# Will this change to a Trainium2 kernel pass its check?

The kernel runs 3 model parts in a row (ditxl, bertb, codegen350) on the 8 cores of one Trainium2 chip. It is written with Tile and Bass and kept as a source tree under src/, which a build step joins into one file. The check builds it, runs it in the instruction-level simulator with the race detector on, and compares the outputs with a reference. The source before the change passes.

## The change

~~~diff
--- a/src/common/attn.py
+++ b/src/common/attn.py
@@ -96,7 +96,7 @@
     dve.reciprocal(a.rec[:], o[:, :, a.e : a.e + 1]).then_inc(s.at_mix, 1)
     dve.wait_ge(s.at_mix, a.b["mix"] + 2 * h + 1)
     dve.tensor_mul(a.mix[:, :, a.e * h : a.e * h + a.e], o[:, :, : a.e], a.rec[:].to_broadcast([128, n, a.e])).then_inc(s.at_mix, 1)
-def second_half(k, a, late={}):
+def second_half(k, a, extra={}):
     n = a.n
     row(k, a, 0, 1)
     empty_row(k, a, 0, 1, k.act)
@@ -105,6 +105,7 @@
         maximum(k, a, 1, i)
         t_tile(k, a, 0, i)
         exp(k, a, 0, i)
+        extra.get(i, lambda: None)()
         if i:
             pv(k, a, 0, i - 1)
     row(k, a, 1, 0)
@@ -119,7 +120,6 @@
             pv(k, a, 1, i - 1)
         else:
             finish(k, a, 0)
-        late.get(i, lambda: None)()
     pv(k, a, 1, n - 1)
     finish(k, a, 1)
 
--- a/src/ditxl/heads.py
+++ b/src/ditxl/heads.py
@@ -1,12 +1,11 @@
 from src.common import attn
-from src.common.warm import warm
 from src.ditxl import config as c
 from src.ditxl import columns, mod, qkv
 def heads(k):
     t = k.t
     zero = dict(pe=0, max=0, row=0, exp=0, pv=0, mix=0)
     return attn.Heads(c.NT, c.E, c.AUG, c.SCALE, (0, 2, 6), (4, 5), (t.d_qT0, t.d_qT1), (t.d_kT0, t.d_kT1), t.d_vA, t.d_pT, t.d_nmax, t.d_rec, t.d_mix, zero)
-def run(k, late):
+def run(k):
     a, s, pe = heads(k), k.s, k.pe
     tile = lambda i: (attn.s_tile(k, a, 0, i), attn.maximum(k, a, 0, i))
     bank = a.o_banks[1]
@@ -18,25 +17,17 @@
     qkv.empty_turn(k, k.act, 0, 1), qkv.empty_turn(k, k.act, 1, 1)
     pe.wait_ge(s.qt_dve, 1)
     tile(0)
-    pe.wait_ge(s.co_dve, 1)
-    qkv.v(k, 0)
     pe.wait_ge(s.qt_act, 2)
     tile(1)
     pe.wait_ge(s.qt_act, 3)
     tile(2)
+    pe.wait_ge(s.co_dve, 1)
+    qkv.v(k, 0)
+    tile(3), tile(4), tile(5)
     qkv.v(k, 1)
-    tile(3)
-    pe.wait_ge(s.qv_act, 2)
-    mod.second_sums(k, bank)
-    mod.second_rest(k, bank)
-    warm(k, a.o_banks[0], 1)
-    tile(4)
-    columns.second_biases(k)
-    mod.second_rows(k, bank)
-    tile(5)
-    warm(k, a.o_banks[0], 2)
     attn.row(k, a, 0, 0)
     attn.empty_row(k, a, 0, 0, k.act)
-    warm(k, a.o_banks[0], 3)
-    attn.second_half(k, a, late)
+    pe.wait_ge(s.qv_act, 2)
+    attn.second_half(k, a, {
+        0: lambda: mod.second_sums(k, bank), 1: lambda: (mod.second_rest(k, bank), columns.second_biases(k)), 3: lambda: mod.second_rows(k, bank)})
 
--- a/src/ditxl/oproj.py
+++ b/src/ditxl/oproj.py
@@ -18,7 +18,7 @@
     ps = k.bank(TURN[u], dt=BF)[:, : c.KC * c.L].rearrange("p (f l) -> p f l", l=c.L)
     pe.wait_ge((s.x_mix0, s.x_mix1)[u], exchange.RECV)
     if u == 0:
-        pe.wait_ge(s.own_dve, 2)
+        pe.wait_ge(s.bc_dve, 1)
     for f in range(c.KC):
         last = pe.transpose(ps[:, f, :], mr[:, 128 * f : 128 * f + 128], t.ident[: c.L, : c.L])
     last.then_inc(s.op_pe, 1)
--- a/src/schedule.py
+++ b/src/schedule.py
@@ -28,15 +28,15 @@
     ln1.ln1(k, lambda: first_vectors(k), lambda: mod.first_total(k, 7))
     mod.apply_first(k)
 def ditxl(k):
-    heads.run(k, {1: lambda: mod.second_total(k, 4), 2: lambda: own.own_rows(k, 4), 3: lambda: bqkv.columns(k, 4)})
+    heads.run(k)
     oproj.send_mix(k)
-    k.pe.wait_ge(k.s.bc_dve, 1)
+    mod.second_total(k, 4)
+    own.own_rows(k, 4)
+    bqkv.columns(k, 4)
+    oproj.project(k, 0), oproj.ln2_start(k, 0), oproj.ln2_end(k, 0), oproj.send_h2(k, 0)
+    oproj.project(k, 1)
     keys.turns(k, 0, (1, 2, 3))
     keys.turned(k, k.pe, 3)
-    oproj.project(k, 0), oproj.ln2_start(k, 0), oproj.ln2_end(k, 0), oproj.send_h2(k, 0)
-    oproj.project(k, 1)
-    keys.turns(k, 3, (1, 2, 3))
-    keys.turned(k, k.pe, 6)
     up.up(k, 0)
     oproj.ln2_start(k, 1)
     up.up(k, 1)
@@ -62,17 +62,17 @@
     up.late(k, 4, 2)
     boproj.ln_start(k)
     k.pe.wait_ge(k.s.up_act, 8)
-    keys.turns(k, 6, (3,))
+    keys.turns(k, 3, (3,))
     boproj.ln_end(k)
     k.act.preload_act_table(ACT.Gelu_apprx_tanh)
     up.gelu(k, 1, 3, 1), up.gelu(k, 1, 4, 2)
-    keys.turned(k, k.pe, 7)
+    keys.turned(k, k.pe, 4)
     ff.up(k), ff.residual(k)
     k.act.preload_act_table_set("natural_log_exp_and_others")
-    keys.turns(k, 7, (6,))
+    keys.turns(k, 4, (6, 7))
     ff.down(k)
     rot.ranks(k), rot.masks(k)
-    keys.turned(k, k.pe, 8)
+    keys.turned(k, k.pe, 6)
     ff.ln_start(k)
     down.down(k, 1, 0, 2)
     ff.ln_end(k)
@@ -82,7 +82,8 @@
     down.down(k, 1, 3, 7)
     rot.rotation(k, 5)
     k.pe.wait_ge(k.s.bd_act, 5)
-    keys.turns(k, 8, (6,))
+    k.pe.wait_ge(k.s.ro_act, 1)
+    keys.turns(k, 6, (6, 7, 0))
     keys.turned(k, k.pe, 9)
     down.residual(k, 1)
 def codegen350(k):
~~~

## Review

From the top of src/schedule.py: which waits and key turns stand around ditxl?

~~~text
$ cat -n src/schedule.py | sed -n '1,80p'
1	from concourse import mybir
2	from src.bertb import ff, qkv as bqkv
3	from src.bertb import heads as bheads
4	from src.bertb import oproj as boproj
5	from src.bertb import out as bout
6	from src.codegen350 import ff as cff
7	from src.codegen350 import keys, rot, scores
8	from src.codegen350 import qkv as cqkv
9	from src import stream_order as stream
10	from src.codegen350.load import COUNTS
11	from src.plan import FIRST, LOADED, SECOND, SUM
12	from src.common import exchange, setup
13	from src.common.warm import warm
14	from src.ditxl import columns, down, heads, ln1, load, mod, oproj, out, own, qkv, up
15	BF, ACT = mybir.dt.bfloat16, mybir.ActivationFunctionType
16	def first_vectors(k):
17	    mod.silu(k)
18	    load.short_rows(k)
19	    columns.first_biases(k, 6)
20	    mod.first(k, 7)
21	def start(k):
22	    k.act.preload_act_table_set("exp_and_others")
23	    setup.constants(k)
24	    load.early(k)
25	    qkv.fixed(k)
26	    mod.cond(k, 7)
27	    k.act.preload_act_table_set("natural_log_exp_and_others")
28	    ln1.ln1(k, lambda: first_vectors(k), lambda: mod.first_total(k, 7))
29	    mod.apply_first(k)
30	def ditxl(k):
31	    heads.run(k, {1: lambda: mod.second_total(k, 4), 2: lambda: own.own_rows(k, 4), 3: lambda: bqkv.columns(k, 4)})
32	    oproj.send_mix(k)
33	    k.pe.wait_ge(k.s.bc_dve, 1)
34	    keys.turns(k, 0, (1, 2, 3))
35	    keys.turned(k, k.pe, 3)
36	    oproj.project(k, 0), oproj.ln2_start(k, 0), oproj.ln2_end(k, 0), oproj.send_h2(k, 0)
37	    oproj.project(k, 1)
38	    keys.turns(k, 3, (1, 2, 3))
39	    keys.turned(k, k.pe, 6)
40	    up.up(k, 0)
41	    oproj.ln2_start(k, 1)
42	    up.up(k, 1)
43	    oproj.ln2_end(k, 1)
44	    k.act.preload_act_table(ACT.Gelu_apprx_tanh)
45	    up.up(k, 2)
46	    bqkv.fixed(k)
47	    down.residual(k, 0)
48	    down.down(k, 0, 0, 6)
49	    oproj.send_h2(k, 1)
50	    down.down(k, 0, 6, 9)
51	    down.total(k, 0, 0), bqkv.hand_over(k, 0)
52	    down.total(k, 0, 1), bqkv.hand_over(k, 1)
53	    for m in range(3):
54	        up.late(k, m, m + 1), up.gelu(k, 1, m, m + 1)
55	    k.act.preload_act_table_set("natural_log_exp_and_others")
56	def bertb(k):
57	    bqkv.products(k), bqkv.empty(k)
58	    bheads.run(k, lambda: (down.total(k, 0, 2), boproj.residual(k)))
59	    boproj.send_mix(k, 8)
60	    up.late(k, 3, 1)
61	    boproj.project(k)
62	    up.late(k, 4, 2)
63	    boproj.ln_start(k)
64	    k.pe.wait_ge(k.s.up_act, 8)
65	    keys.turns(k, 6, (3,))
66	    boproj.ln_end(k)
67	    k.act.preload_act_table(ACT.Gelu_apprx_tanh)
68	    up.gelu(k, 1, 3, 1), up.gelu(k, 1, 4, 2)
69	    keys.turned(k, k.pe, 7)
70	    ff.up(k), ff.residual(k)
71	    k.act.preload_act_table_set("natural_log_exp_and_others")
72	    keys.turns(k, 7, (6,))
73	    ff.down(k)
74	    rot.ranks(k), rot.masks(k)
75	    keys.turned(k, k.pe, 8)
76	    ff.ln_start(k)
77	    down.down(k, 1, 0, 2)
78	    ff.ln_end(k)
79	    down.down(k, 1, 2, 3)
80	    cqkv.hand_over(k)
~~~

In the changed lines of src/schedule.py, key turns number 3, 3, 1, 1, 1 in the old code and 3, 1, 2, 3 in the new. How does keys.turns count, and what does it wait on?

~~~text
$ cat -n src/codegen350/keys.py | sed -n '1,80p'
1	from src.common.kernel import BF
2	from src.common.stream import RING
3	from src.codegen350 import config as c
4	GROUPS = c.B // c.GROUP
5	def tile(k, b):
6	    t = k.t
7	    return (t.c_k0, t.c_k1, t.c_k2, t.c_k3)[b // c.PIECE], b % c.PIECE
8	def key_t(k, b):
9	    v, i = tile(k, b)
10	    return v[:, i, :]
11	ORDER = (6, 7, 8, 9, 10, 11, 0, 1, 2, 3, 4, 5)
12	def turn(k, r, bank):
13	    s, pe, engine = k.s, k.pe, (k.act, k.dve)[r % 2]
14	    first = c.GROUP * ORDER[r]
15	    v, i = tile(k, first)
16	    if i == 0:
17	        n = c.KEYS[first // c.PIECE]
18	        pe.wait_ge(k.ring[n % RING], 16 * (n // RING + 1))
19	    ps = k.bank(bank, dt=BF)
20	    for b in range(c.GROUP):
21	        last = pe.transpose(ps[:, 128 * b : 128 * b + 128], v[:, i + b, :], k.t.ident[:])
22	    last.then_inc(s.ck_pe, 1)
23	    engine.wait_ge(s.ck_pe, r + 1)
24	    out, src = v[:, i : i + c.GROUP, :], ps.rearrange("p (b n) -> p b n", n=128)
25	    if engine is k.act:
26	        engine.copy(out, src).then_inc(s.ck_act, 1)
27	    else:
28	        engine.tensor_copy(out, src).then_inc(s.ck_dve, 1)
29	def turns(k, first, banks):
30	    for i, bank in enumerate(banks):
31	        turn(k, first + i, bank)
32	def turned(k, engine, n):
33	    engine.wait_ge(k.s.ck_act, (n + 1) // 2)
34	    engine.wait_ge(k.s.ck_dve, n // 2)
~~~

What does the end of src/schedule.py run after line 80, where the last key turns and their readers stand?

~~~text
$ cat -n src/schedule.py | sed -n '80,140p'
80	    cqkv.hand_over(k)
81	    out.rows(k, 0)
82	    down.down(k, 1, 3, 7)
83	    rot.rotation(k, 5)
84	    k.pe.wait_ge(k.s.bd_act, 5)
85	    keys.turns(k, 8, (6,))
86	    keys.turned(k, k.pe, 9)
87	    down.residual(k, 1)
88	def codegen350(k):
89	    cqkv.ln_start(k)
90	    down.down(k, 1, 7, 9)
91	    cqkv.ln_end(k)
92	    k.pe.wait_ge(k.s.cl_act, 2)
93	    k.pe.wait_ge(k.s.dn_dve, 18)
94	    keys.turns(k, 9, (6, 7, 3))
95	    k.pe.wait_ge(k.s.cr_dve, rot.ROT)
96	    k.pe.wait_ge(k.s.ro_act, 2)
97	    cqkv.products(k)
98	    keys.turned(k, k.pe, 12)
99	    k.pe.wait_ge(k.s.cq_dve, 4)
100	    scores.scores(k)
101	    for p in range(3):
102	        down.total(k, 1, p)
103	    out.rows(k, 1)
104	def codegen350_end(k):
105	    scores.maximum(k)
106	    k.pe.wait_ge(k.s.ro_act, 4)
107	    bout.rows(k)
108	    cff.up(k)
109	    scores.exps(k)
110	    k.pe.wait_ge(k.s.br_act, 1)
111	    scores.values(k)
112	    cff.gelu(k)
113	    cff.share(k)
114	def program(k):
115	    tc, nc, s, t = k.tc, k.nc, k.s, k.t
116	    k.y0, k.y1 = nc.dram_tensor("y0_rows", [768, 1152], BF), nc.dram_tensor("y1_rows", [384, 768], BF)
117	    def store(*pairs):
118	        for arm in tc.SwitchCoreId([mybir.EngineType.SP], n=128):
119	            if arm.logical % 8 == 0:
120	                for out, src in pairs:
121	                    nc.sync.dma_start(out, src)
122	    used = lambda names: [v[:] for n, v in vars(t).items() if n in names]
123	    first = {(s.enda, 1): used(FIRST) + [k.psum[:]], (s.got0, 1): [k.y0[:, :]]}
124	    for n, tensors in LOADED.items():
125	        first[getattr(s, n), COUNTS[n]] = used(tensors)
126	    with tc.tile_critical(name="layers", done=first):
127	        stream.stream(k)
128	        start(k)
129	        ditxl(k)
130	        bertb(k)
131	        codegen350(k)
132	        k.dve.wait_ge(s.ro_act, 4)
133	        k.dve.wait_ge(s.ck_act, 6)
134	        k.dve.memset(t.c_nm[:], 0.0).then_inc(s.enda, 1)
135	        exchange.wait_rank0(k.sp, [s.x_y0_0, s.x_y0_1], 2, s.sent0, s.own0)
136	        k.sp.nop().then_inc(s.got0, 1)
137	    store((k.outs[0][:, :], k.y0[:, :]))
138	    with tc.tile_critical(name="codegen350", done={(s.end, 1): used(SECOND) + [k.psum[:]], (s.got1, 1): [k.y1[:, :]]}):
139	        codegen350_end(k)
140	        k.dve.memset(t.c_nm[:], 0.0).then_inc(s.end, 1)
~~~

keys.turn waits on the stream ring for a piece's first group, writes a PSUM bank on pe, and copies back on act for even turns, dve for odd; before pe's writes, no wait inside keys.py guards the bank. The end of schedule.py keeps turns(9, (6, 7, 3)) behind cl_act 2 and dn_dve 18. What do the attention helpers wait on, and which banks carry s and o?

~~~text
$ cat -n src/common/attn.py | sed -n '1,80p'
1	from src.common.kernel import ACT, ALU, AX
2	class Heads:
3	    def __init__(self, n, e, aug, scale, slots, o_banks, qT, kT, vA, pT, nmax, rec, mix, base):
4	        self.n, self.e, self.aug, self.scale, self.slots, self.o_banks = n, e, aug, scale, slots, o_banks
5	        self.qT, self.kT, self.vA, self.pT, self.nmax, self.rec, self.mix = qT, kT, vA, pT, nmax, rec, mix
6	        self.b = base
7	def slot(k, a, r):
8	    return k.bank(a.slots[r % 3], 2 if a.n > 4 else 1)
9	def spans(a):
10	    return [(x, min(512, 128 * a.n - x)) for x in range(0, 128 * a.n, 512)]
11	def s_tile(k, a, h, i):
12	    s, pe, n, b = k.s, k.pe, a.n, a.b
13	    if h == 0 and i >= 3:
14	        pe.wait_ge(s.at_max, b["max"] + i - 2)
15	    elif h == 1 and i == 0:
16	        pe.wait_ge(s.at_max, b["max"] + n - 1)
17	    elif h == 1 and i == 1:
18	        pe.wait_ge(s.at_row, b["row"] + 1 + (n > 4))
19	    elif h == 1:
20	        pe.wait_ge(s.at_exp, b["exp"] + i - 1)
21	    r = i if h == 0 else n + 1 + 2 * i
22	    ps = slot(k, a, r)
23	    for x, w in spans(a):
24	        last = pe.matmul(ps[:, x : x + w], a.qT[h][:, 128 * i : 128 * i + 128], a.kT[h][:, x : x + w], start=True, stop=True)
25	    last.then_inc(s.at_pe, 1)
26	def maximum(k, a, h, i):
27	    s, dve, n = k.s, k.dve, a.n
28	    r = i if h == 0 else n + 1 + 2 * i
29	    dve.wait_ge(s.at_pe, a.b["pe"] + seen(a, r))
30	    dve.reduce_max(a.nmax[:, h * n + i : h * n + i + 1], slot(k, a, r)[:, : 128 * n], axis=AX.X, negate=True).then_inc(s.at_max, 1)
31	def parts(a):
32	    return (0, 4, a.n) if a.n > 4 else (0, 0, a.n)
33	def row(k, a, h, p):
34	    s, pe, n, b = k.s, k.pe, a.n, a.b
35	    r = n if h == 0 else 3 * n + 1
36	    first, last = parts(a)[p : p + 2]
37	    if p == 0 and h == 0:
38	        pe.wait_ge(s.at_max, b["max"] + n - 2)
39	    elif p == 0:
40	        pe.wait_ge(s.at_exp, b["exp"] + n - 1)
41	    if first == last:
42	        return
43	    pe.wait_ge(s.at_max, b["max"] + n * h + last)
44	    ps = slot(k, a, r)
45	    for i in range(first, last):
46	        mm = pe.matmul(ps[a.aug : a.aug + 1, 128 * i : 128 * i + 128], a.nmax[:, h * n + i : h * n + i + 1], k.t.ident[:], start=True, stop=True)
47	    mm.then_inc(s.at_pe, 1)
48	def empty_row(k, a, h, p, engine):
49	    n = a.n
50	    r = n if h == 0 else 3 * n + 1
51	    first, last = (128 * x for x in parts(a)[p : p + 2])
52	    if first == last:
53	        return
54	    engine.wait_ge(k.s.at_pe, a.b["pe"] + seen(a, r) - 1 + (p == 1))
55	    out, ps = a.qT[h][a.aug : a.aug + 1, first:last], slot(k, a, r)[a.aug : a.aug + 1, first:last]
56	    done = engine.copy(out, ps) if engine is k.act else engine.tensor_copy(out, ps)
57	    done.then_inc(k.s.at_row, 1)
58	def seen(a, r):
59	    more = a.n > 4
60	    return r + 1 + more * ((r >= a.n) + (r >= 3 * a.n + 1))
61	def t_tile(k, a, h, i):
62	    s, pe, n, b = k.s, k.pe, a.n, a.b
63	    if i == 0:
64	        pe.wait_ge(s.at_row, b["row"] + (h + 1) * (1 + (n > 4)))
65	    if h == 0:
66	        pe.wait_ge(s.at_max, b["max"] + n + i)
67	    elif i == 1:
68	        pe.wait_ge(s.at_exp, b["exp"] + n)
69	    elif i >= 3:
70	        pe.wait_ge(s.at_exp, b["exp"] + n + i - 2)
71	    r = n + 2 + 2 * i if h == 0 else 3 * n + 2 + i
72	    ps = slot(k, a, r)
73	    for x, w in spans(a):
74	        last = pe.matmul(ps[:, x : x + w], a.kT[h][:, 128 * i : 128 * i + 128], a.qT[h][:, x : x + w], start=True, stop=True)
75	    last.then_inc(s.at_pe, 1)
76	def exp(k, a, h, i):
77	    s, act, n = k.s, k.act, a.n
78	    r = n + 2 + 2 * i if h == 0 else 3 * n + 2 + i
79	    act.wait_ge(s.at_pe, a.b["pe"] + seen(a, r))
80	    act.activation(a.pT[:, h, i, :], slot(k, a, r)[:, : 128 * n], ACT.Exp, scale=a.scale).then_inc(s.at_exp, 1)
~~~

The score tiles for n above 4 take two banks each at slots 0, 2 and 6 and the output banks are 4 and 5; waits on at_max, at_row and at_exp guard them. What do pv and finish wait on, and at which point of second_half did late run?

~~~text
$ cat -n src/common/attn.py | sed -n '81,130p'
81	def pv(k, a, h, i):
82	    s, pe, n = k.s, k.pe, a.n
83	    pe.wait_ge(s.at_exp, a.b["exp"] + h * n + i + 1)
84	    w = a.e + 1
85	    o = k.bank(a.o_banks[h])
86	    for j in range(n):
87	        last = pe.matmul(o[:, w * j : w * j + w], a.pT[:, h, i, 128 * j : 128 * j + 128], a.vA[:, i, h, :w], start=i == 0 and j == 0, stop=i == n - 1, skip_group_check=True)
88	    if i == n - 1:
89	        last.then_inc(s.at_pv, 1)
90	def finish(k, a, h):
91	    s, dve, n, w = k.s, k.dve, a.n, a.e + 1
92	    o = k.bank(a.o_banks[h])[:, : n * w].rearrange("p (j w) -> p j w", w=w)
93	    dve.wait_ge(s.at_pv, a.b["pv"] + h + 1)
94	    if h == 1:
95	        dve.wait_ge(s.at_mix, a.b["mix"] + 2)
96	    dve.reciprocal(a.rec[:], o[:, :, a.e : a.e + 1]).then_inc(s.at_mix, 1)
97	    dve.wait_ge(s.at_mix, a.b["mix"] + 2 * h + 1)
98	    dve.tensor_mul(a.mix[:, :, a.e * h : a.e * h + a.e], o[:, :, : a.e], a.rec[:].to_broadcast([128, n, a.e])).then_inc(s.at_mix, 1)
99	def second_half(k, a, late={}):
100	    n = a.n
101	    row(k, a, 0, 1)
102	    empty_row(k, a, 0, 1, k.act)
103	    for i in range(n):
104	        s_tile(k, a, 1, i)
105	        maximum(k, a, 1, i)
106	        t_tile(k, a, 0, i)
107	        exp(k, a, 0, i)
108	        if i:
109	            pv(k, a, 0, i - 1)
110	    row(k, a, 1, 0)
111	    empty_row(k, a, 1, 0, k.dve)
112	    pv(k, a, 0, n - 1)
113	    row(k, a, 1, 1)
114	    empty_row(k, a, 1, 1, k.dve)
115	    for i in range(n):
116	        t_tile(k, a, 1, i)
117	        exp(k, a, 1, i)
118	        if i:
119	            pv(k, a, 1, i - 1)
120	        else:
121	            finish(k, a, 0)
122	        late.get(i, lambda: None)()
123	    pv(k, a, 1, n - 1)
124	    finish(k, a, 1)
~~~

What do mod.sums, rest, rows and total read, write, wait on and increment?

~~~text
$ cat -n src/ditxl/mod.py | sed -n '1,80p'
1	from src.common import exchange
2	from src.common.kernel import ACT, ALU, BF
3	from src.common.setup import IDENT
4	from src.common.stream import RING
5	from src.ditxl import config as c
6	def cond(k, bank):
7	    t, s = k.t, k.s
8	    k.pe.wait_ge(s.su_pool, IDENT)
9	    k.pe.wait_ge(s.rows_m, 32)
10	    ps = k.bank(bank, dt=BF)[:, :2]
11	    k.pe.transpose(ps, t.d_cond[:], t.ident[:2, :2]).then_inc(s.md_pe, 1)
12	    k.dve.wait_ge(s.md_pe, 1)
13	    k.dve.tensor_copy(t.d_cc[:], ps).then_inc(s.md_dve, 1)
14	    k.act.wait_ge(s.md_dve, 1)
15	    k.act.activation(t.d_th[:], t.d_cc[:], ACT.Tanh, scale=0.5).then_inc(s.md_act, 1)
16	    k.dve.wait_ge(s.md_dve, 1)
17	    k.dve.tensor_scalar(t.d_half[:], t.d_cc[:], 0.5, None, ALU.mult).then_inc(s.md_dve, 1)
18	def silu(k):
19	    t, s = k.t, k.s
20	    k.dve.wait_ge(s.md_dve, 2)
21	    k.dve.wait_ge(s.md_act, 1)
22	    k.dve.scalar_tensor_tensor(t.d_silu[:], t.d_th[:], 1.0, t.d_half[:], ALU.add, ALU.mult).then_inc(s.md_dve, 1)
23	def sums(k, ps, w, blocks, load):
24	    t, s, pe = k.t, k.s, k.pe
25	    pe.wait_ge(k.ring[load % RING], 16 * (load // RING + 1))
26	    pe.wait_ge(s.md_dve, 3)
27	    for b in blocks:
28	        pe.matmul(ps[:, b : b + 1], w[:, 128 * b : 128 * b + 128], t.d_silu[:, 0:1], start=b == 0, stop=False, skip_group_check=True)
29	def rest(k, ps, w, n, load, mine, pe_at):
30	    t, s, pe, dve = k.t, k.s, k.pe, k.dve
31	    pe.wait_ge(k.ring[load % RING], 16 * (load // RING + 1))
32	    for b in range(n):
33	        last = pe.matmul(ps[:, b : b + 1], w[:, 128 * b : 128 * b + 128], t.d_silu[:16, 1:2], start=False, stop=True, skip_group_check=True)
34	    last.then_inc(s.md_pe, 1)
35	    dve.wait_ge(s.md_pe, pe_at + 1)
36	    dve.tensor_copy(mine[:], ps[:, :n]).then_inc(s.md_dve, 1)
37	def rows(k, ps, n, mine, out, pe_at, dve_at):
38	    t, s, pe, dve = k.t, k.s, k.pe, k.dve
39	    pe.wait_ge(s.md_dve, dve_at + 1)
40	    pe.wait_ge(s.su_pool, IDENT + 1)
41	    pe.matmul(ps[:n, :128], mine[:], t.ident_f[:], start=True, stop=True).then_inc(s.md_pe, 1)
42	    dve.wait_ge(s.md_pe, pe_at + 2)
43	    dve.tensor_copy(out[:], ps[:n, :128]).then_inc(s.md_dve, 1)
44	    k.pool.wait_ge(s.md_dve, dve_at + 2)
45	def total(k, bank, n, every, sem, dve_at):
46	    t, s, pe = k.t, k.s, k.pe
47	    pe.wait_ge(sem, exchange.RECV)
48	    pe.wait_ge(s.md_dve, dve_at + 2)
49	    for r in range(8):
50	        last = pe.matmul(k.bank(bank)[:, :n], every[:, r, :], t.ident_f[:n, :n], start=r == 0, stop=r == 7)
51	    last.then_inc(s.md_pe, 1)
52	def first(k, bank):
53	    t, ps = k.t, k.bank(bank)
54	    sums(k, ps, t.d_wm1, range(c.M1), c.WM1)
55	    rest(k, ps, t.d_wm1b, c.M1, c.WM1 + 1, t.d_m1, 1)
56	    rows(k, ps, c.M1, t.d_m1, t.d_m1r, 1, 3)
57	    exchange.gather(k, t.d_m1a[:], t.d_m1r[:], k.s.x_m1, "R b f -> S b R f")
58	def first_total(k, bank):
59	    t, s, dve = k.t, k.s, k.dve
60	    total(k, bank, c.M1, t.d_m1a, s.x_m1, 3)
61	    ps = k.bank(bank)
62	    dve.wait_ge(s.md_pe, 4)
63	    dve.wait_ge(s.b1_dve, 1)
64	    dve.tensor_add(t.d_sh1[:], ps[:, 0:9], t.d_b1[:, 0:9]).then_inc(s.md_dve, 1)
65	    dve.tensor_add(t.d_sc1[:], ps[:, 9:18], t.d_b1[:, 9:18]).then_inc(s.md_dve, 1)
66	def apply_first(k):
67	    t, s, dve, act = k.t, k.s, k.dve, k.act
68	    dve.wait_ge(s.md_dve, 7)
69	    dve.wait_ge(s.ln_ev, c.NT)
70	    act.wait_ge(s.md_dve, 7)
71	    act.wait_ge(s.ln_ev, c.NT)
72	    for j in range(c.KC):
73	        sc, sh = t.d_sc1[:, j : j + 1], t.d_sh1[:, j : j + 1]
74	        if j % 3 == 2:
75	            act.activation(t.d_hT[:, j, :], t.d_xT[:, j, :], ACT.Identity, bias=sh, scale=sc).then_inc(s.md_ha, 1)
76	        else:
77	            dve.tensor_scalar(t.d_hT[:, j, :], t.d_xT[:, j, :], sc, sh, ALU.mult, ALU.add).then_inc(s.md_h, 1)
78	def second_sums(k, bank):
79	    sums(k, k.bank(bank), k.t.d_wm2, range(c.M2), c.WM2)
80	def second_rest(k, bank):
~~~

The diff hands bank a.o_banks[1] to second_sums, second_rest and second_rows; pv of head 1 writes it later, and its own wait is on at_exp. What do oproj.send_mix, project, ln2_start, ln2_end and send_h2 wait on, and which banks do they take?

~~~text
$ cat -n src/ditxl/oproj.py | sed -n '1,80p'
1	from src.common import exchange
2	from src.common.kernel import ALU, BF
3	from src.common.norm_t import Norm, affine, center, copies, mean_pe, scaled, variance
4	from src.common.stream import RING
5	from src.ditxl import config as c
6	PE, DVE, ACT = 6, 15, 6
7	TURN = (0, 4)
8	GROUP = ((1, 2, 3), (5, 0, 4))
9	STATS = ((6, 7), (5, 0))
10	def send_mix(k):
11	    t, s = k.t, k.s
12	    k.pool.wait_ge(s.at_mix, 4)
13	    for u, h in enumerate(c.HALVES):
14	        exchange.scatter(k, t.d_mr[:, u], t.d_mix[64 * h : 64 * h + 64], (s.x_mix0, s.x_mix1)[u], "R (S a) j f -> S (a j) R f")
15	def project(k, u):
16	    t, s, pe, dve = k.t, k.s, k.pe, k.dve
17	    mr = t.d_mr[:, u].rearrange("p r f -> p (r f)")
18	    ps = k.bank(TURN[u], dt=BF)[:, : c.KC * c.L].rearrange("p (f l) -> p f l", l=c.L)
19	    pe.wait_ge((s.x_mix0, s.x_mix1)[u], exchange.RECV)
20	    if u == 0:
21	        pe.wait_ge(s.own_dve, 2)
22	    for f in range(c.KC):
23	        last = pe.transpose(ps[:, f, :], mr[:, 128 * f : 128 * f + 128], t.ident[: c.L, : c.L])
24	    last.then_inc(s.op_pe, 1)
25	    dve.wait_ge(s.op_pe, PE * u + 1)
26	    dve.tensor_tensor(t.d_mT[:, u], ps, t.d_cols[:, c.B_V : c.B_V + 9].unsqueeze(2).to_broadcast([128, c.KC, c.L]), ALU.add).then_inc(s.op_dve, 1)
27	    pe.wait_ge(s.op_dve, DVE * u + 1)
28	    if u == 0:
29	        for i in (c.WO, c.WO + 1):
30	            pe.wait_ge(k.ring[i % RING], 16 * (i // RING + 1))
31	    for g in range(3):
32	        out = k.bank(GROUP[u][g])
33	        for m in range(3):
34	            f = 3 * g + m
35	            for j in range(c.KC):
36	                last = pe.matmul(out[:, c.L * m : c.L * m + c.L], t.d_wo[:, j, 128 * f : 128 * f + 128], t.d_mT[:, u, j, :], start=j == 0, stop=j == c.KC - 1)
37	        last.then_inc(s.op_pe, 1)
38	        dve.wait_ge(s.op_pe, PE * u + 2 + g)
39	        for m in range(3):
40	            f = 3 * g + m
41	            last = dve.scalar_tensor_tensor(t.d_r[:, u, f, :], out[:, c.L * m : c.L * m + c.L], t.d_mod[:, 0, f : f + 1], t.d_xb[:, u, f, :], ALU.mult, ALU.add)
42	        last.then_inc(s.op_dve, 1)
43	def ln2(k, u):
44	    t, s = k.t, k.s
45	    base = {"pe": PE * u + 4, "dve": DVE * u + 1, "act": ACT * u}
46	    return Norm(t.d_r[:, u], t.d_rb[:, u], t.d_c[:, u], t.d_sq[:, u], t.d_rstd[:, u], t.d_t[:, u], t.eps6[:], c.D, STATS[u], (s.op_pe, s.op_dve, s.op_act), base)
47	def ln2_start(k, u):
48	    m = ln2(k, u)
49	    copies(k, m, 3), mean_pe(k, m, 3), center(k, m, 3)
50	def ln2_end(k, u):
51	    m, t = ln2(k, u), k.t
52	    variance(k, m, 3), scaled(k, m, 3), affine(k, m, 3, t.d_h2[:, u], t.d_mod[:, 2, :], t.d_mod[:, 1, :])
53	def send_h2(k, u):
54	    t, s = k.t, k.s
55	    for p in range(c.PIECES):
56	        k.pool.wait_ge(s.op_dve, DVE * u + 6 + 3 * p + 3)
57	        if p and u == 0:
58	            k.pool.wait_ge(s.sent_h2, exchange.SENT * p)
59	        f = slice(3 * p, 3 * p + 3)
60	        exchange.gather(k, (t.d_h2a0, t.d_h2a1)[u][:, :, f, :], t.d_h2[:, u, f, :], getattr(s, f"x_h2_{u}{p}"), "R p k l -> S p R k l", sent=s.sent_h2)
~~~

Which banks do ditxl.qkv.tokens, turn, empty_turn and v use, and what do they wait on?

~~~text
$ cat -n src/ditxl/qkv.py | sed -n '1,80p'
1	from src.common.kernel import ACT, ALU
2	from src.common.stream import RING
3	from src.ditxl import config as c
4	TILE_BANK = (6, 7, 0, 1, 2, 3)
5	V_BANK = (4, 5)
6	TURN_BANK = ((6, 0), (2, 6))
7	def fixed(k):
8	    t, s, pool = k.t, k.s, k.pool
9	    todo = [(t.d_vA[:, :, :, c.E : c.E + 1], 1.0)] + [(v[64:128, :], 0.0) for v in (t.d_qT0, t.d_kT0, t.d_qT1, t.d_kT1)]
10	    todo += [(v[c.AUG : c.AUG + 1, :], 1.0) for v in (t.d_kT0, t.d_kT1)]
11	    pool.wait_ge(s.su_pool, 9)
12	    for i, (out, value) in enumerate(todo):
13	        pool.wait_ge(s.su_fix, i)
14	        pool.memset(out, value).then_inc(s.su_fix, 1)
15	FIXED = 7
16	def tokens(k):
17	    t, s, pe = k.t, k.s, k.pe
18	    pe.wait_ge(s.w_q, 16)
19	    pe.wait_ge(k.ring[c.WK % RING], 16 * (c.WK // RING + 1))
20	    for j in range(c.KC):
21	        pe.wait_ge((s.md_h, s.md_h, s.md_ha)[j % 3], (2 * (j // 3) + 1, 2 * (j // 3) + 2, j // 3 + 1)[j % 3])
22	        for n in range(c.NT):
23	            last = pe.matmul(k.bank(TILE_BANK[n])[:, :288], t.d_hT[:, j, 128 * n : 128 * n + 128], t.d_wqkv[:, 0:2, j, :], start=j == 0, stop=j == c.KC - 1)
24	            if j == c.KC - 1:
25	                last.then_inc(s.qk_pe, 1)
26	    for n in range(c.NT):
27	        engine, done = ((k.act, s.qk_act), (k.dve, s.qk_dve))[n % 2]
28	        engine.wait_ge(s.qk_pe, n + 1)
29	        src = k.bank(TILE_BANK[n])[:, :288]
30	        (engine.copy(t.d_qk[:, n, :], src) if engine is k.act else engine.tensor_copy(t.d_qk[:, n, :], src)).then_inc(done, 1)
31	def v(k, u):
32	    t, s, pe, act = k.t, k.s, k.pe, k.act
33	    if u == 0:
34	        pe.wait_ge(s.w_v, 16)
35	    ps = k.bank(V_BANK[u])
36	    for i in range(3):
37	        for j in range(c.KC):
38	            n = 128 * (3 * u + i)
39	            last = pe.matmul(ps[:, 144 * i : 144 * i + 144], t.d_hT[:, j, n : n + 128], t.d_wqkv[:, 2, j, :], start=j == 0, stop=j == c.KC - 1)
40	    last.then_inc(s.qv_pe, 1)
41	    act.wait_ge(s.qv_pe, u + 1)
42	    act.copy(t.d_vA[:, 3 * u : 3 * u + 3, :, : c.E], ps[:, :432].rearrange("p (i h e) -> p i h e", i=3, h=2)).then_inc(s.qv_act, 1)
43	def turn(k, h):
44	    t, s, pe = k.t, k.s, k.pe
45	    pe.wait_ge(s.qk_act, 3)
46	    pe.wait_ge(s.qk_dve, 3)
47	    for i in range(2):
48	        if (h, i) == (1, 1):
49	            pe.wait_ge(s.qt_act, 1)
50	        ps = k.bank(TURN_BANK[h][i], 2)
51	        for n in range(c.NT):
52	            at = 144 * i + c.E * h
53	            last = pe.matmul(ps[: c.E, 128 * n : 128 * n + 128], t.d_qk[:, n, at : at + c.E], t.ident[:], start=True, stop=True)
54	        last.then_inc(s.qt_pe, 1)
55	def empty_turn(k, engine, i, h):
56	    t, s = k.t, k.s
57	    out = ((t.d_qT0, t.d_qT1), (t.d_kT0, t.d_kT1))[i][h][: c.E, :]
58	    at = (c.B_Q, c.B_K)[i] + h
59	    ps, bias = k.bank(TURN_BANK[h][i], 2)[: c.E, : c.T], t.d_cols[: c.E, at : at + 1]
60	    engine.wait_ge(s.co_dve, 1)
61	    engine.wait_ge(s.su_fix, FIXED)
62	    engine.wait_ge(s.qt_pe, 2 * h + i + 1)
63	    if engine is k.act:
64	        engine.activation(out, ps, ACT.Identity, bias=bias).then_inc(s.qt_act, 1)
65	    else:
66	        engine.tensor_scalar(out, ps, bias, None, ALU.add).then_inc(s.qt_dve, 1)
~~~

Bank 5, which v(1) fills, is read by act's copy up to qv_act 2. Hazards to settle: banks 1-3 of project and the first key turns, bank reuse by turns 3 to 8, bank 0 in turn 8, and second_rows against pv of head 1. Which banks do ff.up, residual, down and ln_start use?

~~~text
$ cat -n src/bertb/ff.py | sed -n '1,63p'
1	from src.common.kernel import ACT, ALU
2	from src.common.norm_t import Norm, affine, center, copies, mean_pe, scaled, variance
3	from src.common.stream import RING
4	from src.bertb import config as c
5	UP, DOWN, STATS = (3, 0, 1), (4, 5), (6, 7)
6	PER = c.HC // 3
7	def up(k):
8	    t, s, pe, act = k.t, k.s, k.pe, k.act
9	    pe.wait_ge(s.rows_u, 16)
10	    at = lambda q, i: k.bank(UP[q])[:, c.L * i : c.L * i + c.L]
11	    for q in range(3):
12	        if q == 2:
13	            pe.wait_ge(s.up_act, 9)
14	        for i in range(PER):
15	            m = PER * q + i
16	            pe.matmul(at(q, i), t.b_up[:], t.ident[: c.HC, m : m + 1].to_broadcast([c.HC, c.L]), start=i == 0, stop=False, skip_group_check=True)
17	    for q in range(3):
18	        for i in range(PER):
19	            m = PER * q + i
20	            if m % 6 == 0:
21	                n = c.WUP[m // 6]
22	                w = (t.b_wup0, t.b_wup1, t.b_wup2, t.b_wup3)[m // 6]
23	                pe.wait_ge(k.ring[n % RING], 16 * (n // RING + 1))
24	            for j in range(c.KC):
25	                if m == 0:
26	                    pe.wait_ge(s.bo_dve, 7 + j)
27	                last = pe.matmul(at(q, i), w[:, j, 128 * (m % 6) : 128 * (m % 6) + 128], t.b_x1[:, j, :], start=False, stop=j == c.KC - 1, skip_group_check=True)
28	        last.then_inc(s.bu_pe, 1)
29	        act.wait_ge(s.bu_pe, q + 1)
30	        act.activation(t.b_hid[:, PER * q : PER * q + PER, :], k.bank(UP[q])[:, : PER * c.L].rearrange("p (m l) -> p m l", l=c.L), ACT.Gelu_apprx_tanh).then_inc(s.bu_act, 1)
31	def residual(k):
32	    t, s, dve = k.t, k.s, k.dve
33	    dve.wait_ge(s.bo_dve, 12)
34	    dve.tensor_tensor(t.b_x1b[:], t.b_x1[:], t.b_cols[:, c.B_DOWN : c.B_DOWN + 6].unsqueeze(2).to_broadcast([128, c.KC, c.L]), ALU.add).then_inc(s.bd_dve, 1)
35	def down(k):
36	    t, s, pe, dve = k.t, k.s, k.pe, k.dve
37	    for q in range(3):
38	        pe.wait_ge(s.bu_act, q + 1)
39	        for n in ((0, 1), (2,), (3,))[q]:
40	            n = c.WDN[n]
41	            pe.wait_ge(k.ring[n % RING], 16 * (n // RING + 1))
42	        for f in range(c.KC):
43	            out = k.bank(DOWN[f // 3])[:, c.L * (f % 3) : c.L * (f % 3) + c.L]
44	            for j in range(PER * q, PER * q + PER):
45	                w = (t.b_wdn0, t.b_wdn1, t.b_wdn2, t.b_wdn3)[j // 6]
46	                last = pe.matmul(out, w[:, j % 6, 128 * f : 128 * f + 128], t.b_hid[:, j, :], start=j == 0 and f % 3 == 0, stop=j == c.HC - 1, skip_group_check=True)
47	            if q == 2 and f % 3 == 2:
48	                last.then_inc(s.bd_pe, 1)
49	    dve.wait_ge(s.bd_dve, 1)
50	    for g in range(2):
51	        dve.wait_ge(s.bd_pe, g + 1)
52	        f = slice(3 * g, 3 * g + 3)
53	        out = k.bank(DOWN[g])[:, : 3 * c.L].rearrange("p (f l) -> p f l", l=c.L)
54	        dve.tensor_tensor(t.b_r[:, f, :], out, t.b_x1b[:, f, :], ALU.add).then_inc(s.bd_dve, 1)
55	def ln(k):
56	    t, s = k.t, k.s
57	    return Norm(t.b_r[:], t.b_rb[:], t.b_c[:], t.b_sq[:], t.b_rstd[:], t.b_t[:], t.eps5[:], c.D, STATS, (s.bd_pe, s.bd_dve, s.bd_act), {"pe": 2, "dve": 1, "act": 0})
58	def ln_start(k):
59	    m = ln(k)
60	    copies(k, m, 2), mean_pe(k, m, 2), center(k, m, 2)
61	def ln_end(k):
62	    m, t = ln(k), k.t
63	    variance(k, m, 2), scaled(k, m, 2), affine(k, m, 2, t.b_y[:], t.b_cols[:, c.G_M : c.G_M + 6], t.b_cols[:, c.B_M : c.B_M + 6])
~~~

Which banks do boproj.project, ln_start and ln_end use, and which of their reads end before the later key turns?

~~~text
$ cat -n src/bertb/oproj.py | sed -n '1,44p'
1	from src.common import exchange
2	from src.common.kernel import ALU, BF
3	from src.common.norm_t import Norm, affine, center, copies, mean_pe, scaled, variance
4	from src.common.stream import RING
5	from src.bertb import config as c
6	TURN, GROUP, STATS = 0, (4, 5), (6, 7)
7	def residual(k):
8	    t, s, dve = k.t, k.s, k.dve
9	    dve.wait_ge(s.rd_dve, 7)
10	    dve.wait_ge(s.bc_dve, 1)
11	    dve.tensor_tensor(t.b_xb[:], t.d_y[:, 0, : c.KC, :], t.b_cols[:, c.B_O : c.B_O + 6].unsqueeze(2).to_broadcast([128, c.KC, c.L]), ALU.add).then_inc(s.bo_dve, 1)
12	def send_mix(k, at_mix):
13	    k.pool.wait_ge(k.s.at_mix, at_mix)
14	    exchange.scatter(k, k.t.b_mr[:], k.t.b_mix[:], k.s.x_bmix, "R (S b) i f -> S (i b) R f")
15	def project(k):
16	    t, s, pe, dve = k.t, k.s, k.pe, k.dve
17	    ps = k.bank(TURN, dt=BF)[:, : c.KC * c.L].rearrange("p (f l) -> p f l", l=c.L)
18	    pe.wait_ge(s.x_bmix, exchange.RECV)
19	    for f in range(c.KC):
20	        last = pe.transpose(ps[:, f, :], t.b_mr[:, f, :], t.ident[: c.L, : c.L])
21	    last.then_inc(s.bo_pe, 1)
22	    dve.wait_ge(s.bo_pe, 1)
23	    dve.tensor_tensor(t.b_mT[:], ps, t.b_cols[:, c.B_V : c.B_V + 6].unsqueeze(2).to_broadcast([128, c.KC, c.L]), ALU.add).then_inc(s.bo_dve, 1)
24	    pe.wait_ge(k.ring[c.WO % RING], 16 * (c.WO // RING + 1))
25	    pe.wait_ge(s.bo_dve, 2)
26	    for g in range(2):
27	        out = k.bank(GROUP[g])[:, : 3 * c.L]
28	        for m in range(3):
29	            f = 3 * g + m
30	            for j in range(c.KC):
31	                last = pe.matmul(out[:, c.L * m : c.L * m + c.L], t.b_wo[:, j, 128 * f : 128 * f + 128], t.b_mT[:, j, :], start=j == 0, stop=j == c.KC - 1)
32	        last.then_inc(s.bo_pe, 1)
33	        dve.wait_ge(s.bo_pe, 2 + g)
34	        f = slice(3 * g, 3 * g + 3)
35	        dve.tensor_tensor(t.b_r[:, f, :], out.rearrange("p (f l) -> p f l", l=c.L), t.b_xb[:, f, :], ALU.add).then_inc(s.bo_dve, 1)
36	def ln(k):
37	    t, s = k.t, k.s
38	    return Norm(t.b_r[:], t.b_rb[:], t.b_c[:], t.b_sq[:], t.b_rstd[:], t.b_t[:], t.eps5[:], c.D, STATS, (s.bo_pe, s.bo_dve, s.bo_act), {"pe": 3, "dve": 2, "act": 0})
39	def ln_start(k):
40	    m = ln(k)
41	    copies(k, m, 2), mean_pe(k, m, 2), center(k, m, 2)
42	def ln_end(k):
43	    m, t = ln(k), k.t
44	    variance(k, m, 2), scaled(k, m, 2), affine(k, m, 2, t.b_x1[:], t.b_cols[:, c.G_A : c.G_A + 6], t.b_cols[:, c.B_A : c.B_A + 6])
~~~

In which order do the norm_t helpers read and write the two stats banks, and what orders them?

~~~text
$ cat -n src/common/norm_t.py | sed -n '1,46p'
1	from src.common.kernel import ACT, ALU
2	class Norm:
3	    def __init__(self, r, rb, c, sq, rstd, t, eps, width, banks, sems, base, sums=None):
4	        self.r, self.rb, self.c, self.sq, self.rstd, self.t, self.eps, self.width = r, rb, c, sq, rstd, t, eps, width
5	        self.banks, self.pe, self.dve, self.act, self.base = banks, *sems, base
6	        self.chunks, self.tokens = r.shape[1], r.shape[2]
7	        self.sums = list(range(self.chunks)) if sums is None else sums
8	def copies(k, m, groups):
9	    n = m.chunks // groups
10	    for g in range(groups):
11	        k.act.wait_ge(m.dve, m.base["dve"] + g + 1)
12	        k.act.copy(m.rb[:, n * g : n * g + n, :], m.r[:, n * g : n * g + n, :]).then_inc(m.act, 1)
13	def mean_pe(k, m, groups):
14	    n = m.chunks // groups
15	    ps = k.bank(m.banks[0])[:, : m.tokens]
16	    for i, j in enumerate(m.sums):
17	        if i < m.chunks and i % n == 0:
18	            k.pe.wait_ge(m.act, m.base["act"] + i // n + 1)
19	        last = k.pe.matmul(ps, k.t.ones[:], m.rb[:, j, :], start=i == 0, stop=i == len(m.sums) - 1)
20	    last.then_inc(m.pe, 1)
21	def center(k, m, groups):
22	    shape = [128, m.chunks, m.tokens]
23	    ps = k.bank(m.banks[0])[:, : m.tokens].unsqueeze(1).to_broadcast(shape)
24	    k.dve.wait_ge(m.pe, m.base["pe"] + 1)
25	    k.dve.wait_ge(m.dve, m.base["dve"] + groups)
26	    k.dve.scalar_tensor_tensor(m.c, ps, 1.0 / m.width, m.r, ALU.mult, ALU.subtract, reverse1=True).then_inc(m.dve, 1)
27	    k.act.wait_ge(m.dve, m.base["dve"] + groups + 1)
28	    k.act.activation(m.sq, m.c, ACT.Square, scale=float(m.width) ** -0.5).then_inc(m.act, 1)
29	def variance(k, m, groups):
30	    ps = k.bank(m.banks[1])[:, : m.tokens]
31	    k.pe.wait_ge(m.act, m.base["act"] + groups + 1)
32	    for i, j in enumerate(m.sums):
33	        last = k.pe.matmul(ps, k.t.ones[:], m.sq[:, j, :], start=i == 0, stop=i == len(m.sums) - 1)
34	    last.then_inc(m.pe, 1)
35	    k.act.wait_ge(m.pe, m.base["pe"] + 2)
36	    k.act.activation(m.rstd, ps, ACT.Ln, bias=m.eps).then_inc(m.act, 1)
37	    k.act.wait_ge(m.act, m.base["act"] + groups + 2)
38	    k.act.activation(m.rstd, m.rstd, ACT.Exp, scale=-0.5).then_inc(m.act, 1)
39	def scaled(k, m, groups):
40	    k.dve.wait_ge(m.act, m.base["act"] + groups + 3)
41	    k.dve.tensor_mul(m.t, m.c, m.rstd.unsqueeze(1).to_broadcast([128, m.chunks, m.tokens])).then_inc(m.dve, 1)
42	def affine(k, m, groups, out, gain, bias, of=None):
43	    k.dve.wait_ge(m.dve, m.base["dve"] + groups + 2)
44	    for j in range(out.shape[1]):
45	        i = j if of is None else of[j]
46	        k.dve.tensor_scalar(out[:, j, :], m.t[:, i, :], gain[:, j : j + 1], bias[:, j : j + 1], ALU.mult, ALU.add).then_inc(m.dve, 1)
~~~

bertb ff.ln frees banks 6 and 7 by bd_act 5; boproj.ln frees them by the bo_dve 7 wait in ff.up; rotation has bank 5. Open is bank 0 and bank 7 before turns 7 and 8. Which banks does out.rows(k, 0) use, and what does ro_act 1 mark?

~~~text
$ cat -n src/ditxl/out.py | sed -n '1,18p'
1	from src.common import exchange
2	from src.common.kernel import BF
3	from src.ditxl import config as c
4	BANKS = ((0, 4), (1, 2))
5	def rows(k, u):
6	    t, s, pe, act = k.t, k.s, k.pe, k.act
7	    pe.wait_ge(s.rd_dve, 10 * u + 10)
8	    for i, (b, f0, n) in enumerate(((BANKS[u][0], 0, 5), (BANKS[u][1], 5, 4))):
9	        ps = k.bank(b, dt=BF)[: c.L, :]
10	        for f in range(n):
11	            last = pe.transpose(ps[:, 128 * f : 128 * f + 128], t.d_y[:, u, f0 + f, :], t.ident[:])
12	        last.then_inc(s.ro_pe, 1)
13	        act.wait_ge(s.ro_pe, 2 * u + i + 1)
14	        act.copy(t.d_out[:, u, 128 * f0 : 128 * (f0 + n)], ps[:, : 128 * n]).then_inc(s.ro_act, 1)
15	    h = c.HALVES[u]
16	    k.pool.wait_ge(s.ro_act, 2 * u + 2)
17	    k.pool.wait_ge(s.x_hand_c, exchange.RECV)
18	    exchange.to_rank0(k, lambda r: k.y0[384 * h + c.L * r : 384 * h + c.L * (r + 1), :], t.d_out[:, u, :], (s.x_y0_0, s.x_y0_1)[u], s.sent0, s.own0)
~~~

out.rows(k, 0) uses banks 0 and 4, and ro_act 1 marks act's read of bank 0, which frees turn 8. After the change the order 3, 1, 2, 3, 3 still makes twelve turns, and the final waits fit. No hazard was seen to fire; ln1, exchange, the bertb heads and codegen350 qkv were not read. Does the changed kernel pass the check?

## Verdict

1. The change moves the second mod steps into second_half, the total, own rows and columns behind send_mix, and delays key turns.
2. Bank 5: qv_act 2 frees it from v(1). second_rows' dve copy precedes empty_row(1, 0) on dve, and t_tile(1, 0) waits for that at_row before pv of head 1.
3. Turns 0 to 2: project(1) waits op_dve 16, past the dve reads of banks 1 to 3; turned(3) precedes up.up.
4. Turn 3 takes bank 3 behind up_act 8, where turn 6 stood before the change. Turns 4 and 5: ff.up waits bo_dve 7, after the reads of banks 6 and 7; turned(6) precedes ff.ln_start.
5. Turns 6 to 8: bd_act 5 frees 6 and 7, ro_act 1 frees bank 0. Counts 5 and 4 meet turned(9).
6. The weightiest risk, bank 7 or 0 in new turns, is closed. Unread files, such as exchange.py, likely change nothing.

Forecast: passes.

## The check

~~~text
tile_stack_ditxl_bertb_codegen350.py: 43 modules, 1807 lines
Relative error of output 0 in the simulator: 2.491e-03
Relative error of output 1 in the simulator: 5.698e-03
Relative error of output 2 in the simulator: 7.306e-03
1 passed
~~~

## What the pass rests on

The check passed, with relative errors 2.491e-03, 5.698e-03 and 7.306e-03. Bank 0 is new for key turn 8, and src/ditxl/out.py has act read that bank up to ro_act 1, which the change now waits for on pe. Does the kernel fail once that one wait is taken away?

The pe wait for ro_act 1 guards PSUM bank 0. out.rows(k, 0) transposes d_y into bank 0 and act copies it to d_out with the first ro_act increment; turn 8 then transposes keys into the same bank. The bd_act 5 wait marks act work issued before that copy, and the dn_dve and cr_dve waits of down and rotation mark dve work, so none of those read waits orders the copy. Without ro_act 1, turn 8's pe writes should race with act's read.

~~~diff
--- a/src/schedule.py
+++ b/src/schedule.py
@@ -82,7 +82,6 @@
     down.down(k, 1, 3, 7)
     rot.rotation(k, 5)
     k.pe.wait_ge(k.s.bd_act, 5)
-    k.pe.wait_ge(k.s.ro_act, 1)
     keys.turns(k, 6, (6, 7, 0))
     keys.turned(k, k.pe, 9)
     down.residual(k, 1)
~~~

The build should pass; the race detector should stop the run with a RaceCondition on PSUM bank 0, between the pe transposes of key turn 8 and the act copy in src/ditxl/out.py line 14.

~~~text
tile_stack_ditxl_bertb_codegen350.py: 43 modules, 1806 lines
E   concourse.bass_interp.WorkerRaceCondition: Worker process crashed during simulation: 1 (exit code 1), 2 (exit code 1), 3 (exit code 1), 4 (exit code 1), 5 (exit code 1), 6 (exit code 1), 7 (exit code 1), 8 (exit code 1)
E   Worker 1 raised bass_rust.PsumBankConflict: PSUM bank conflict (core 0): PE WRITE(banks) and the earlier Activation READ(banks) both use PSUM bank 0, partitions 0-31, and nothing orders them: the earlier instruction is Activation instruction #92 and engine PE is only synchronized with Activation instructions through #91. Two engines may not access one 2048-byte PSUM bank within the same 32-partition quadrant at the same time, reads included and whether or not their bytes overlap (here partitions 0-47 on Activation and 0-127 on PE): the bank is one single-ported RAM per partition and the hardware does not arbitrate. On trn2 the NEFF runs to completion and NRT reports TRAINIUM_NC_ERROR_TYPE_PSUM_COLLISION (NRT_EXEC_COMPLETED_WITH_ERR, code 1004), a colliding read can return corrupted data and a colliding Activation or DVE write is mostly dropped; measured for every pairing of a PE write, an Activation read or write and a DVE read or write in one block, clean across quadrants and across banks. Order the two with a semaphore wait, or put them on different banks. (neuron-cc's schedule
E   Prior Instruction I-4060 : ACT TensorCopy wait:S[ro_pe]>=1 out=[dt.bfloat16@timed_kernel/d_out_193_set:[[2304, 48], [1, 640]]] in=[dt.bfloat16@banks_set:[[8192, 48], [1, 640]]]  update:S[ro_act]++1 layer=timed_kernel
E   Current Instruction I-4409 :  PE Matmult out=[dt.bfloat16@banks_set:[[8192, 128], [1, 128]]] in=[dt.bfloat16@timed_kernel/ident_94_set:[[128, 128], [1, 128]], dt.bfloat16@timed_kernel/c_k0_248_set+2048:[[3072, 128], [1, 128]]] start_tensor_calc=True stop_tensor_calc=True is_transpose=True tile_size=(128, 128) tile_position=(0, 0)  layer=timed_kernel
E   Prior READ AP: PhysicalAccessPattern(ap=[[8192, 48], [1, 640]], offset=0, dtype=dt.bfloat16, dynamic_ap_info=None, memref='banks', memsetref='banks_set', shape_register=None, bass_ap=None)
E   Current WRITE AP: PhysicalAccessPattern(ap=[[8192, 128], [1, 128]], offset=0, dtype=dt.bfloat16, dynamic_ap_info=None, memref='banks', memsetref='banks_set', shape_register=None, bass_ap=None)
E   Prior Instruction Traceback:
E     File "test_sim_stack_ditxl_bertb_codegen350.py", line 1161, in test_tile_stack_ditxl_bertb_codegen350
E       _rtest()
E     File "test_sim_stack_ditxl_bertb_codegen350.py", line 867, in test_tile_stack_ditxl_bertb_codegen350
E       _ret = tile_stack_ditxl_bertb_codegen350_kernel(tc, ins, outs)
E     File "src/main.py:27, in tile_stack_ditxl_bertb_codegen350_kernel
E       schedule__program(k)
E     File "src/schedule.py:130, in schedule__program
E       schedule__bertb(k)
E     File "src/schedule.py:81, in schedule__bertb
E       ditxl_out__rows(k, 0)
E     File "src/ditxl/out.py:14, in ditxl_out__rows
E       act.copy(t.d_out[:, u, 128 * f0 : 128 * (f0 + n)], ps[:, : 128 * n]).then_inc(s.ro_act, 1)
E   Current Instruction Traceback:
E     File "test_sim_stack_ditxl_bertb_codegen350.py", line 1161, in test_tile_stack_ditxl_bertb_codegen350
E       _rtest()
E     File "test_sim_stack_ditxl_bertb_codegen350.py", line 867, in test_tile_stack_ditxl_bertb_codegen350
E       _ret = tile_stack_ditxl_bertb_codegen350_kernel(tc, ins, outs)
E     File "src/main.py:27, in tile_stack_ditxl_bertb_codegen350_kernel
E       schedule__program(k)
E     File "src/schedule.py:130, in schedule__program
E       schedule__bertb(k)
E     File "src/schedule.py:85, in schedule__bertb
E       codegen350_keys__turns(k, 6, (6, 7, 0))
E     File "src/codegen350/keys.py:31, in codegen350_keys__turns
E       codegen350_keys__turn(k, first + i, bank)
E     File "src/codegen350/keys.py:21, in codegen350_keys__turn
E       last = pe.transpose(ps[:, 128 * b : 128 * b + 128], v[:, i + b, :], k.t.ident[:])
E   (The other workers' errors are in this exception's `raised`, and on stderr.)
1 failed
~~~

## Why

In src/schedule.py the changed kernel puts key turn 8 into PSUM bank 0, which out.rows(k, 0) also uses: act copies that bank to d_out in src/ditxl/out.py and increments ro_act. The PE wait for ro_act 1 places turn 8's transposes after that copy, and the check passed. With that wait alone removed, worker 1 raised PsumBankConflict on bank 0: PE was synchronized only through Activation instruction #91, and the copy is #92. The runs do not isolate the other moved steps, such as second_total or turns 0 to 7.

In these runs, turn 8 held where PE's waits reached the last earlier read of its bank by another engine, and failed where they stopped one act instruction short of it.

Read before the verdict: src/schedule.py:1-80, src/codegen350/keys.py:1-80, src/schedule.py:80-140, src/common/attn.py:1-80, src/common/attn.py:81-130, src/ditxl/mod.py:1-80, src/ditxl/oproj.py:1-80, src/ditxl/qkv.py:1-80, src/bertb/ff.py:1-63, src/bertb/oproj.py:1-44, src/common/norm_t.py:1-46, src/ditxl/out.py:1-18.
